# Will this change to a Trainium2 kernel pass its check?

The kernel runs 3 model parts in a row (siglip, confl, internlm) on the 8 cores of one Trainium2 chip. It is written with Tile and Bass and kept as a source tree under src/, which a build step joins into one file. The check builds it, runs it in the instruction-level simulator with the race detector on, and compares the outputs with a reference. The source before the change passes.

## The change

~~~diff
--- a/src/internlm/cache.py
+++ b/src/internlm/cache.py
@@ -4,13 +4,12 @@
     past = e.ins["internlm_k_past"].rearrange("b o s e -> (b o s) e")
     for c in chunks:
         e.stream.whole((e.il.KT[c], past[c * 1024 : c * 1024 + 1024, :].rearrange("(p j) e -> p j e", j=RUN)))
-def turn_keys(e, chunks, act_only=False):
+def turn_keys(e, chunks):
     nc, A = e.nc, e.A
     pe, dv, ac = sems(e, "pe", "dv", "ac")
     for c in chunks:
         kt, bank = e.il.KT[c], 6 + c % 2
-        by_act = act_only or c % 2
-        who = ac if by_act else dv
+        who = ac if c % 2 else dv
         with e.tc.tile_critical(done={(pe, 1): aps(e.c.ident_b) + banks(e, bank), (who, 1): [kt[:], *banks(e, bank)]}):
             ps = A.bf(bank, 8, 128)
             for j in range(RUN):
@@ -18,7 +17,7 @@
             op.then_inc(pe, 1)
             dst = kt[:].rearrange("p b (j a) -> p j b a", j=RUN)
             src = ps.rearrange("p j (b a) -> p j b a", b=8)
-            if by_act:
+            if c % 2:
                 nc.scalar.wait_ge(pe, 1)
                 nc.scalar.copy(dst, src).then_inc(ac, 1)
             else:
--- a/src/schedule.py
+++ b/src/schedule.py
@@ -58,7 +58,8 @@
     cf_qkv.qkv(e)
     cf_attn.attention(e)
     cf_proj.window(e)
-    keep_warm(e, 7, 12)
+    cache.turn_keys(e, range(0, 3))
+    keep_warm(e, 5, 4)
     cf_proj.project(e)
     e.stream.after(e.cf.mixr)
     cf_load.weights_ffn2(e)
@@ -70,21 +71,22 @@
     conv.taps(e)
     conv.finish(e)
     cf_ffn.norm_second(e)
-    cache.turn_keys(e, range(0, 5))
+    cache.turn_keys(e, range(3, 8))
     sg_ffn.turned(e)
     sg_ffn.send(e)
     il_qkv.merge(e, range(0, 4))
     e.stream.after(e.cf.hall1)
     cache.load_values(e, range(3, 4))
     cf_ffn.second(e)
-    cache.turn_keys(e, range(5, 11))
+    cache.turn_keys(e, range(8, 15))
     cf_ffn.total(e)
     e.stream.after(e.cf.recv2)
     sg_ffn.store(e)
     cf_out.output(e)
     cf_out.turned(e)
     il_qkv.merge(e, range(4, 8))
-    cache.turn_keys(e, range(11, 16), act_only=True)
+    cache.turn_keys(e, range(15, 16))
+    keep_warm(e, 5, 9)
 def internlm(e):
     il_qkv.qkv(e)
     cf_out.send(e)
@@ -93,7 +95,7 @@
     il_attn.scores(e)
     il_attn.mix(e)
     il_out.residual(e)
-    keep_warm(e, 7, 18)
+    keep_warm(e, 7, 12)
     il_out.output(e)
 def run(e):
     siglip(e)
~~~

## Review

The diff adds a call of cache.turn_keys for chunks 0 to 2 before cf_proj.project in src/schedule.py, gives the later calls new ranges, and changes keep_warm calls. This read starts at the schedule hunks: which calls stand around the moved turn_keys?

~~~text
$ cat -n src/schedule.py | sed -n '1,80p'
1	from src.common import consts
2	from src.common.order import keep_warm
3	from src.confl import attn as cf_attn, conv, ffn as cf_ffn, load as cf_load, out as cf_out, proj as cf_proj, qkv as cf_qkv
4	from src.internlm import attn as il_attn, cache, load as il_load, out as il_out, qkv as il_qkv
5	from src.siglip import attn as sg_attn, ffn as sg_ffn, load as sg_load, norm_in, proj as sg_proj, qkv as sg_qkv
6	def siglip(e):
7	    sg_load.first(e)
8	    e.pid_dve, e.pid_pool = e.nc.vector.partition_id(), e.nc.gpsimd.partition_id()
9	    keep_warm(e, 5, 14)
10	    norm_in.norm_in(e)
11	    sg_load.vectors(e)
12	    sg_load.weights(e)
13	    cf_load.rows(e)
14	    il_load.rows(e)
15	    consts.edges(e)
16	    cf_load.weights_ffn1(e)
17	    sg_qkv.qkv(e)
18	    sg_attn.attention(e)
19	    sg_proj.residual_in(e)
20	    sg_ffn.prepare(e)
21	    keep_warm(e, 6, 18)
22	    e.stream.after(e.sg.mixr)
23	    cache.load_keys(e, range(0, 8))
24	    sg_proj.project(e)
25	    cf_load.vectors(e)
26	    il_load.vectors(e)
27	    cf_load.rotary(e)
28	    cf_ffn.prepare(e, "f1", e.cf.f1up, 6)
29	    e.stream.after(e.sg.hall1)
30	    cf_load.weights_qkv(e)
31	    cache.load_values(e, range(0, 2))
32	    cf_load.diagonals(e, range(0, 1))
33	    keep_warm(e, 7, 6)
34	    sg_ffn.up(e)
35	    cf_load.diagonals(e, range(1, 2))
36	    sg_ffn.down(e)
37	    cf_qkv.prepare(e)
38	    keep_warm(e, 6, 5)
39	    sg_ffn.total(e)
40	def confl(e):
41	    cf_ffn.norm_first(e)
42	    cf_load.diagonals(e, range(2, 5))
43	    keep_warm(e, 7, 22)
44	    e.stream.after(e.cf.hall1)
45	    cf_load.weights_out(e)
46	    il_load.angles(e)
47	    cf_ffn.first(e)
48	    cf_load.diagonals(e, range(5, 8))
49	    keep_warm(e, 6, 8)
50	    cf_ffn.total(e)
51	    cf_qkv.normed(e)
52	    cf_qkv.halo(e)
53	    keep_warm(e, 7, 12)
54	    e.stream.after(e.cf.hall1)
55	    cf_load.weights_pw1(e, 0)
56	    cf_load.weights_pw1(e, 1)
57	    cf_load.weights_pw2(e)
58	    cf_qkv.qkv(e)
59	    cf_attn.attention(e)
60	    cf_proj.window(e)
61	    keep_warm(e, 7, 12)
62	    cf_proj.project(e)
63	    e.stream.after(e.cf.mixr)
64	    cf_load.weights_ffn2(e)
65	    cache.load_keys(e, range(8, 16))
66	    conv.gate(e)
67	    il_load.weights_qkv(e)
68	    cache.load_values(e, range(2, 3))
69	    cf_ffn.prepare(e, "f2", e.cf.f2up, 0)
70	    conv.taps(e)
71	    conv.finish(e)
72	    cf_ffn.norm_second(e)
73	    cache.turn_keys(e, range(0, 5))
74	    sg_ffn.turned(e)
75	    sg_ffn.send(e)
76	    il_qkv.merge(e, range(0, 4))
77	    e.stream.after(e.cf.hall1)
78	    cache.load_values(e, range(3, 4))
79	    cf_ffn.second(e)
80	    cache.turn_keys(e, range(5, 11))
~~~

The lines show load_keys(0..7) at line 23, load_keys(8..15) at line 65, window at line 60 and project at line 62; the diff puts the new first turn_keys between these two. What keep_warm touches was not shown. This read follows the diff into src/internlm/cache.py: which banks, tiles, engines and semaphores does turn_keys use?

~~~text
$ cat -n src/internlm/cache.py | sed -n '1,60p'
1	from src.common.order import aps, banks, sems
2	CHUNKS, RUN = 16, 8
3	def load_keys(e, chunks):
4	    past = e.ins["internlm_k_past"].rearrange("b o s e -> (b o s) e")
5	    for c in chunks:
6	        e.stream.whole((e.il.KT[c], past[c * 1024 : c * 1024 + 1024, :].rearrange("(p j) e -> p j e", j=RUN)))
7	def turn_keys(e, chunks, act_only=False):
8	    nc, A = e.nc, e.A
9	    pe, dv, ac = sems(e, "pe", "dv", "ac")
10	    for c in chunks:
11	        kt, bank = e.il.KT[c], 6 + c % 2
12	        by_act = act_only or c % 2
13	        who = ac if by_act else dv
14	        with e.tc.tile_critical(done={(pe, 1): aps(e.c.ident_b) + banks(e, bank), (who, 1): [kt[:], *banks(e, bank)]}):
15	            ps = A.bf(bank, 8, 128)
16	            for j in range(RUN):
17	                op = nc.tensor.transpose(ps[:, j, :], kt[:, j, :], e.c.ident_b[:])
18	            op.then_inc(pe, 1)
19	            dst = kt[:].rearrange("p b (j a) -> p j b a", j=RUN)
20	            src = ps.rearrange("p j (b a) -> p j b a", b=8)
21	            if by_act:
22	                nc.scalar.wait_ge(pe, 1)
23	                nc.scalar.copy(dst, src).then_inc(ac, 1)
24	            else:
25	                nc.vector.wait_ge(pe, 1)
26	                nc.vector.tensor_copy(dst, src).then_inc(dv, 1)
27	def load_values(e, chunks):
28	    past = e.ins["internlm_v_past"].rearrange("b o s e -> s (b o) e")
29	    e.stream.whole(*[(e.il.V[c], past[:, c * 32 : c * 32 + 32, :]) for c in chunks])
~~~

This grep, from the names in the diff and line 2 of src/schedule.py, asks where keep_warm, sems, banks and aps are defined, and where il.KT is placed and used across src.

~~~text
$ grep -rnE 'def (keep_warm|sems|banks|aps|bf|f32|whole|after)\b|\bKT\b|"KT' src
src/internlm/attn.py:12:        (pe, 2): aps(*s.KT, s.qT, s.st, e.c.ident_f) + banks(e, 5, 6), (ac, 3): aps(s.pf, s.small) + banks(e, 6),
src/internlm/attn.py:17:            op = nc.tensor.matmul(ps[:, :, b], lhsT=s.KT[b // 8][:, b % 8, :], rhs=s.qT[:, :, b], start=True, stop=True)
src/internlm/plan.py:1:from src.common.arena import ACT, BF, CONST, F32, KT, MID, W_A, W_B, W_C
src/internlm/plan.py:9:    **{f"KT{c}": (KT + 2048 * c, [128, 8, 128], BF) for c in range(16)},
src/internlm/cache.py:6:        e.stream.whole((e.il.KT[c], past[c * 1024 : c * 1024 + 1024, :].rearrange("(p j) e -> p j e", j=RUN)))
src/internlm/cache.py:11:        kt, bank = e.il.KT[c], 6 + c % 2
src/common/arena.py:10:KT = 96832
src/common/arena.py:30:    def f32(self, b, *shape):
src/common/arena.py:32:    def bf(self, b, *shape):
src/common/stream.py:14:    def whole(self, *items):
src/common/stream.py:23:    def after(self, tile):
src/common/order.py:11:def sems(e, *names):
src/common/order.py:20:def keep_warm(e, bank, n):
src/common/order.py:24:def aps(*tensors):
src/common/order.py:26:def banks(e, *numbers):
~~~

The cache lines show turn_keys transposing into bank 6 + c % 2 on nc.tensor and copying back over KT[c] on nc.scalar or nc.vector; the grep places keep_warm, sems, aps and banks in src/common/order.py. Hazards to decide: banks 6 and 7 shared with a live tile, KT bytes shared with a live tile, semaphore counts, queue order. What do sems, banks, aps and keep_warm do there?

~~~text
$ cat -n src/common/order.py | sed -n '1,50p'
1	from concourse import mybir
2	AF = mybir.ActivationFunctionType
3	SEMS = {
4	    "pe": "PE", "ss": "PE scores", "tt": "PE turned", "pv": "PE mixes", "fp": "PE fill",
5	    "dv": "DVE", "mx": "DVE maxima", "ev": "DVE evacuations", "mo": "DVE mixes",
6	    "ac": "ACT", "pp": "ACT exponentials", "ea": "ACT evacuations", "fe": "ACT fill",
7	    "po": "Pool",
8	}
9	def allocate(tc):
10	    return {n: tc.alloc_semaphore(n) for n in SEMS}
11	def sems(e, *names):
12	    return [e.sem[n] for n in names]
13	def table(e, func):
14	    return e.nc.scalar.activation(e.c.scrap[:, 1:2], e.c.scrap[:, 0:1], func)
15	def busy(e, bank, n):
16	    ones = e.c.ones_b
17	    for _ in range(n):
18	        op = e.nc.tensor.matmul(e.A.f32(bank, 512), lhsT=ones[:], rhs=ones[:, 0:1].to_broadcast([128, 512]), start=True, stop=True)
19	    return op
20	def keep_warm(e, bank, n):
21	    pe = e.sem["pe"]
22	    with e.tc.tile_critical(done={(pe, 1): [e.c.ones_b[:], *banks(e, bank)]}):
23	        busy(e, bank, n).then_inc(pe, 1)
24	def aps(*tensors):
25	    return [t[:] for t in tensors]
26	def banks(e, *numbers):
27	    return [e.A.bank[b][:] for b in numbers]
~~~

The lines show keep_warm writing a whole bank under a pe count of 1, and tile_critical listing tiles and banks for each count. From the constant KT = 96832 at src/common/arena.py:10, the open hazards include bytes that KT[c] shares with others and banks held across the moved calls. Where do the regions of the arena begin, and how are the banks made?

~~~text
$ cat -n src/common/arena.py | sed -n '1,60p'
1	from concourse import mybir
2	BF, F32 = mybir.dt.bfloat16, mybir.dt.float32
3	SIZE = {BF: 2, F32: 4}
4	BASE = 16512
5	TOTAL = 212_800
6	CONST = 0
7	W_A = 6144
8	W_B = 55872
9	W_C = 72256
10	KT = 96832
11	MID = 129600
12	ACT = 160320
13	def nbytes(shape, dtype):
14	    n = SIZE[dtype]
15	    for d in shape[1:]:
16	        n *= d
17	    return n
18	class Arena:
19	    def __init__(self, nc):
20	        self.nc, self.placed = nc, {}
21	        self.slab = nc.alloc_sbuf_tensor("slab", [128, TOTAL + 32], mybir.dt.uint8)
22	        self.bank = [nc.alloc_psum_tensor(f"bank{i}", [128, 512], F32) for i in range(8)]
23	    def place(self, name, shape, dtype, offset):
24	        end = offset + nbytes(shape, dtype)
25	        assert offset % 32 == 0 and end <= TOTAL, (name, offset, end)
26	        self.placed[name] = (offset, end)
27	        return self.nc.alloc_sbuf_tensor_at(name, list(shape), dtype, offset=BASE + offset)
28	    def place_all(self, plan, prefix=""):
29	        return Placed({k: self.place(prefix + k, s, d, o) for k, (o, s, d) in plan.items()})
30	    def f32(self, b, *shape):
31	        return view(self.bank[b][:], shape)
32	    def bf(self, b, *shape):
33	        return view(self.bank[b][:].bitcast(BF), shape)
34	class Placed:
35	    def __init__(self, tensors):
36	        self.__dict__.update(tensors)
37	        for k, t in tensors.items():
38	            if k[-1].isdigit() and k.rstrip("0123456789") + "0" in tensors:
39	                self.__dict__.setdefault(k.rstrip("0123456789"), []).append(t)
40	def view(ap, shape):
41	    n = 1
42	    for d in shape:
43	        n *= d
44	    ap = ap[:, 0:n]
45	    if len(shape) == 1:
46	        return ap
47	    names = "abcd"[: len(shape)]
48	    return ap.rearrange(f"p ({' '.join(names)}) -> p {' '.join(names)}", **dict(zip(names, shape)))
~~~

The arena puts KT at 96832 and MID at 129600, so sixteen tiles of 2048 bytes fill exactly that span (96832 + 16 x 2048 = 129600); the banks are eight PSUM tensors of 512 F32. From KT and W_C in src/common/arena.py: which plan entries are placed on KT, on W_C or close below it, and may thus share bytes with KT[0] to KT[15]?

~~~text
$ grep -rnE '\bKT [+*-]|\(KT\b|W_C\b|\(W_B \+ [1-9][0-9]{4}' src
src/internlm/plan.py:1:from src.common.arena import ACT, BF, CONST, F32, KT, MID, W_A, W_B, W_C
src/internlm/plan.py:8:    "wo": (W_C + 16384, [128, 16, 256], BF),
src/internlm/plan.py:9:    **{f"KT{c}": (KT + 2048 * c, [128, 8, 128], BF) for c in range(16)},
src/common/arena.py:9:W_C = 72256
src/confl/plan.py:1:from src.common.arena import ACT, BF, CONST, F32, MID, W_A, W_B, W_C
src/confl/plan.py:5:    "rows2": (W_C + 22528, [128, 128], BF),
src/confl/plan.py:17:    "wqkv": (W_C, [128, K, 384], BF),
src/confl/plan.py:18:    "wo": (W_C + 6144, [128, K, 1024], BF),
src/confl/plan.py:22:    "f2up": (W_C, [128, K, 512], BF),
src/confl/plan.py:23:    "f2down": (W_C + 8192, [128, 4, 1024], BF),
~~~

The entries found leave wo ending at 72256 + 16384 + 8192 = 96832, the start of KT, so it stops at the border; confl and siglip entries placed from other bases were not excluded. From plan entries of that form: which tiles of the plans, with their offsets and shapes, could lie across 96832 to 129600?

~~~text
$ grep -rnE '\((W_A|W_B|MID|CONST|ACT|[A-Z_]+)?( ?[+-] ?)?[0-9a-z_* +]*, \[[0-9A-Z]+.*\], (BF|F32)|^[A-Z_, ]+ = ' src
src/main.py:12:ALL = ("core_a", "core_b", "hbm")
src/main.py:13:TRANSFERS = 38
src/internlm/config.py:1:D, B, S, DH = 2048, 128, 128, 128
src/internlm/config.py:2:EPS, SCALE = 1e-6, 0.088388348
src/internlm/config.py:3:SHARDS = {
src/internlm/attn.py:5:OP, AF, AX = mybir.AluOpType, mybir.ActivationFunctionType, mybir.AxisListType
src/internlm/plan.py:2:PLAN = {
src/internlm/plan.py:3:    "rows": (MID + 11520, [128, 128], BF),
src/internlm/plan.py:4:    "cols": (CONST + 5952, [128, 16], F32),
src/internlm/plan.py:5:    "cos": (CONST + 1824, [128, 64], BF),
src/internlm/plan.py:6:    "sin": (CONST + 1952, [128, 64], BF),
src/internlm/plan.py:7:    "wqkv": (W_A + 32768, [128, 16, 512], BF),
src/internlm/plan.py:8:    "wo": (W_C + 16384, [128, 16, 256], BF),
src/internlm/plan.py:9:    **{f"KT{c}": (KT + 2048 * c, [128, 8, 128], BF) for c in range(16)},
src/internlm/plan.py:10:    **{f"V{c}": (W_A + 8192 * c, [128, 32, 128], BF) for c in range(4)},
src/internlm/plan.py:11:    "z": (ACT, [128, 8, 128], BF),
src/internlm/plan.py:12:    "sq": (ACT + 2048, [128, 8, 128], BF),
src/internlm/plan.py:13:    "small": (ACT + 4096, [128, 128], F32),
src/internlm/plan.py:14:    "qr": (ACT + 8704, [128, 3, 128], F32),
src/internlm/plan.py:15:    "t1": (ACT + 10240, [128, 3, 128], F32),
src/internlm/plan.py:16:    "t2": (ACT + 11776, [128, 3, 128], F32),
src/internlm/plan.py:17:    "vb": (ACT + 13824, [128, 128], BF),
src/internlm/plan.py:18:    "qT": (ACT + 14080, [128, 2, 128], BF),
src/internlm/plan.py:19:    "st": (ACT + 14592, [128, 2, 128], F32),
src/internlm/plan.py:20:    "pf": (ACT + 15616, [128, 2, 128], F32),
src/internlm/plan.py:21:    "pb": (ACT + 16640, [128, 2, 128], BF),
src/internlm/plan.py:22:    "PT": (ACT + 17152, [128, 2, 128], BF),
src/internlm/plan.py:23:    "pdiag": (ACT + 17664, [128, 2, 128], BF),
src/internlm/plan.py:24:    "mixT": (ACT + 18176, [128, 256], BF),
src/internlm/plan.py:25:    "mall": (ACT + 18688, [128, 8, 256], BF),
src/internlm/plan.py:26:    "xres": (ACT + 22784, [128, 256], BF),
src/internlm/plan.py:27:    "own": (ACT + 23296, [128, 2, 128], BF),
src/internlm/plan.py:28:    "y2": (ACT + 24832, [128, 256], BF),
src/internlm/plan.py:29:    "yall": (W_B + 4096, [128, 8, 256], BF),
src/internlm/plan.py:30:    **{f"w{k}": (W_B + 8192 + 1024 * k, [128, 512], BF) for k in range(8)},
src/internlm/plan.py:31:    "tmp": (MID + 25600, [128, 2, 512], F32),
src/internlm/plan.py:33:ARRIVALS = ("mall", "yall")
src/internlm/cache.py:2:CHUNKS, RUN = 16, 8
src/internlm/qkv.py:3:OP, AF, AX = mybir.AluOpType, mybir.ActivationFunctionType, mybir.AxisListType
src/internlm/out.py:3:OP = mybir.AluOpType
(208 lines in all)
~~~

The printed part of that list shows internlm entries outside KT's span, except KT itself; the rest of 208 lines was cut off. The order matters more: line 23 loads KT[0..7] ahead of every turn, and line 65 loads KT[8..15] ahead of the turns of chunks 8 to 15, so each turn follows the load of its own keys in the schedule. Next, from banks(e, bank) in turn_keys: which code of src/confl/attn.py holds bank 5, 6 or 7 across the new calls?

~~~text
$ grep -rnE 'banks\(|A\.(f32|bf)\(|A\.bank|tile_critical|busy\(|keep_warm|common\.attn|^def ' src/confl/attn.py
12:            ps = A.bf(5, 4, 2, DH)
18:def attention(e):
30:        "fill": {(fill.pe, 1): aps(s.vT, e.c.ident_b) + banks(e, 5), (fill.sem, 1): aps(s.v) + banks(e, 5)},
~~~

The lines of src/confl/attn.py show bank 5 in the fill, at line 12 and line 30; no tile_critical stands in that file, so the section is opened elsewhere. This read follows that hit: which engines, banks and done lists does attention use?

~~~text
$ cat -n src/confl/attn.py | sed -n '1,50p'
1	from src.common import attn
2	from src.common.order import aps, banks, sems
3	from src.confl.config import DH, PAD, WW
4	class Fill:
5	    v_ready = 1
6	    def __init__(self, e):
7	        self.e = e
8	        self.pe, self.sem = sems(e, "fp", "fe")
9	    def __call__(self, i):
10	        nc, s, A = self.e.nc, self.e.cf, self.e.A
11	        if i == 3:
12	            ps = A.bf(5, 4, 2, DH)
13	            for t in range(4):
14	                op = nc.tensor.transpose(ps[:, t, :, :].rearrange("p h e -> p (h e)"), s.vT[:, t * 128 : (t + 1) * 128], self.e.c.ident_b[:])
15	            op.then_inc(self.pe, 1)
16	            nc.scalar.wait_ge(self.pe, 1)
17	            nc.scalar.copy(s.v[:, :, :, 0:DH], ps).then_inc(self.sem, 1)
18	def attention(e):
19	    nc, s = e.nc, e.cf
20	    nc.gpsimd.memset(s.v[:, :, :, DH : DH + 1], 1.0)
21	    nc.gpsimd.memset(s.PT[:, :, :, 0:PAD], 1.0)
22	    nc.gpsimd.memset(s.PT[:, :, :, 512 + PAD :], 1.0)
23	    q, k = [s.q0[:], s.q1[:]], [s.k[:], s.k[:]]
24	    fill = Fill(e)
25	    def send(h, n):
26	        return [(0, WW, s.mixs[0:WW, 4 * n : 4 * n + 4, h * DH : (h + 1) * DH])]
27	    windows = [(4 + w // 4, w % 4, 4, 64 * w, WW) for w in range(8)]
28	    tensors = {
29	        "qk": [s.q0, s.q1, s.k], "small": s.small, "send": [s.mixs],
30	        "fill": {(fill.pe, 1): aps(s.vT, e.c.ident_b) + banks(e, 5), (fill.sem, 1): aps(s.v) + banks(e, 5)},
31	    }
32	    attn.attention(e, "cf_attn", q, k, s.v, s.P, s.PT, s.small[:, 0:8], s.small[:, 16:32], send, DH, PAD, windows, fill, tensors)
33	    e.X.scatter(s.mixr[:], s.mixs[:])
~~~

The lines show attention ending in e.X.scatter into mixr, windows given as (4 + w // 4, ...) and bank 5 listed under the fill semaphores fp and fe; its section is in src.common attn, imported at line 1. Hazards still open: bank 6 or 7 kept by the mixes, and a done entry that leaves a bank unguarded. Which banks, engines and counts does that section list?

~~~text
$ cat -n src/common/attn.py | sed -n '14,85p'
14	        h, t = divmod(i, 4)
15	        if i >= 2:
16	            nc.tensor.wait_ge(pp, i - 1)
17	        nc.tensor.matmul(A.f32(i % 2, 512), lhsT=q[h][:, t * 128 : (t + 1) * 128], rhs=k[h], start=True, stop=True).then_inc(ss, 1)
18	    def maximum(i):
19	        nc.vector.wait_ge(ss, i + 1)
20	        nc.vector.tensor_reduce(nm[:, i : i + 1], A.f32(i % 2, 512), axis=AX.X, op=OP.max, negate=True).then_inc(mx, 1)
21	    def exponent(i):
22	        nc.scalar.wait_ge(mx, i + 1)
23	        if i >= 3:
24	            nc.scalar.wait_ge(tt, i - 2)
25	        nc.scalar.activation(P[:, i % 3, :], A.f32(i % 2, 512), AF.Exp, bias=nm[:, i : i + 1]).then_inc(pp, 1)
26	    def turn(i):
27	        nc.tensor.wait_ge(pp, i + 1)
28	        if i >= 2:
29	            nc.tensor.wait_ge(ev, on_dve(i - 2))
30	            nc.tensor.wait_ge(ea, (i - 1) // 4)
31	        pt = A.bf(2 + i % 2, 4, 128)
32	        for kt in range(4):
33	            op = nc.tensor.transpose(pt[:, kt, :], P[:, i % 3, kt * 128 : (kt + 1) * 128], e.c.ident_b[:])
34	        op.then_inc(tt, 1)
35	    def empty(i):
36	        h, t = divmod(i, 4)
37	        dst, src = PT[:, h, :, pad + t * 128 : pad + (t + 1) * 128], A.bf(2 + i % 2, 4, 128)
38	        if i % 4 == 3:
39	            nc.scalar.wait_ge(tt, i + 1)
40	            nc.scalar.copy(dst, src).then_inc(ea, 1)
41	        else:
42	            nc.vector.wait_ge(tt, i + 1)
43	            nc.vector.tensor_copy(dst, src).then_inc(ev, 1)
44	    def mix(h):
45	        nc.tensor.wait_ge(ev, on_dve(4 * h + 3))
46	        nc.tensor.wait_ge(ea, h + 1)
47	        nc.tensor.wait_ge(fl, fill.v_ready)
48	        for n, (bank, part, parts, first, w) in enumerate(windows):
49	            ps = A.f32(bank + len(groups) * h, parts, dh + 1)[0:w, part, :]
50	            for kt in range(4):
51	                op = nc.tensor.matmul(ps, lhsT=PT[:, h, kt, first : first + w], rhs=v[:, kt, h, :], start=kt == 0, stop=kt == 3)
52	            if (n + 1) % per == 0:
53	                op.then_inc(pv, 1)
54	    def finish(h):
55	        for n, bank in enumerate(groups):
56	            g = len(groups) * h + n
57	            parts = windows[n * per][2]
58	            ps, d = A.f32(bank + len(groups) * h, parts, dh + 1)[0:width], den[0:width, g * per : (g + 1) * per]
59	            nc.vector.wait_ge(pv, g + 1)
60	            nc.vector.reciprocal(d, ps[:, :, dh]).then_inc(mo, 1)
61	            nc.vector.wait_ge(mo, 2 * g + 1)
62	            rows = send(h, n)
63	            for j, (lo, hi, out) in enumerate(rows):
64	                part = d[lo:hi].unsqueeze(2).to_broadcast([hi - lo, per, dh])
65	                op = nc.vector.tensor_tensor(out, ps[lo:hi, :, 0:dh], part, OP.mult)
66	            op.then_inc(mo, 1)
67	    done = {
68	        (pv, 2 * len(groups)): aps(PT, v) + banks(e, 4, 5, 6, 7),
69	        (ss, 8): aps(*tensors["qk"]) + banks(e, 0, 1), (tt, 8): aps(P, e.c.ident_b) + banks(e, 2, 3), (mx, 8): aps(tensors["small"]) + banks(e, 0, 1),
70	        (pp, 8): aps(P, tensors["small"]) + banks(e, 0, 1), (ev, 6): aps(PT) + banks(e, 2, 3), (ea, 2): aps(PT) + banks(e, 2, 3),
71	        (mo, 4 * len(groups)): aps(tensors["small"], *tensors["send"]) + banks(e, 4, 5, 6, 7),
72	        **tensors["fill"],
73	    }
74	    with e.tc.tile_critical(done=done):
75	        for i in range(2):
76	            score(i)
77	            maximum(i)
78	        exponent(0)
79	        for i in range(8):
80	            fill(i)
81	            if i + 1 < 8:
82	                exponent(i + 1)
83	            if i + 2 < 8:
84	                score(i + 2)
85	                maximum(i + 2)
~~~

The section lists banks 4 to 7 under pv and mo, and mo comes from nc.vector after the last read in finish, so those banks are named as released after the mixes. The new calls stand between cf_proj.window and cf_proj.project: does either, in src/confl/proj.py, keep a result in bank 5, 6 or 7 across that gap?

~~~text
$ cat -n src/confl/proj.py | sed -n '1,60p'
1	from concourse import bass, mybir
2	from src.common import norm, proj
3	from src.confl.config import COL2, K, PAD, W, WW
4	from src.confl.ffn import vec
5	OP = mybir.AluOpType
6	def window(e):
7	    nc, s = e.nc, e.cf
8	    bo = vec(s, "b_o")
9	    pid = e.pid_pool
10	    nc.gpsimd.tensor_tensor(s.xw[:, :, PAD : PAD + W], s.xf[:], norm.spread(bo, W), OP.add)
11	    left = s.halo[:, bass.ds(pid, 1), :, PAD : 2 * PAD].rearrange("p a k t -> p (a k) t")
12	    right = s.halo[:, bass.ds(pid + 2, 1), :, 0:PAD].rearrange("p a k t -> p (a k) t")
13	    nc.gpsimd.tensor_tensor(s.xw[:, :, 0:PAD], left, norm.spread(bo, PAD), OP.add)
14	    nc.gpsimd.tensor_tensor(s.xw[:, :, PAD + W : WW], right, norm.spread(bo, PAD), OP.add)
15	def project(e):
16	    s = e.cf
17	    used = {"src": [s.mixr, s.mixT], "x": [s.xw], "cols": [s.cols2], "out": [s.xa], "copy": [s.xaw]}
18	    bv = s.cols2[:, COL2["b_v"] : COL2["b_v"] + 8]
19	    proj.project(e, K, WW, s.wo, s.xw, s.xa, s.xaw, [0, 1, 2, 3], used, recv=s.mixr[:].rearrange("p r f -> p (r f)"), bias=bv, src=s.mixT)
~~~

Window runs on nc.gpsimd and names no bank; project passes the banks [0, 1, 2, 3], so neither holds bank 5, 6 or 7 in these lines. The new keep_warm(e, 5, 9) comes after il_qkv.merge and cf_out.turned and before il_qkv.qkv: which lines of src name bank 5, 6 or 7, or place a PSUM view or list, and does any keep data across that call?

~~~text
$ grep -rnE 'banks\(e, [^)]*[567]|A\.(f32|bf)\(([5-7]|bank|b,|[a-z]+ \+)|\[[0-9, ]*[567][0-9, ]*\], used|def (merge|turned|output|send|qkv|second|total)\(|bank = |A\.bank' src
src/internlm/attn.py:10:    ps, turned = A.f32(5, 2, B), A.f32(6, 2, B)
src/internlm/attn.py:12:        (pe, 2): aps(*s.KT, s.qT, s.st, e.c.ident_f) + banks(e, 5, 6), (ac, 3): aps(s.pf, s.small) + banks(e, 6),
src/internlm/attn.py:13:        (dv, 9): aps(s.pb), (dv, 12): aps(s.st, s.pf, s.pdiag, e.c.ident_f, s.small) + banks(e, 5, 6),
src/internlm/attn.py:52:    pt, ps = A.bf(7, 2, B), A.f32(0, 2, B)
src/internlm/attn.py:54:        (pe, 2): aps(s.pb, s.vb, s.pdiag, s.PT, *s.V, e.c.ident_b) + banks(e, 0, 7), (dv, 1): aps(s.PT) + banks(e, 7), (ac, 1): aps(s.mixT) + banks(e, 0),
src/internlm/cache.py:11:        kt, bank = e.il.KT[c], 6 + c % 2
src/internlm/cache.py:15:            ps = A.bf(bank, 8, 128)
src/internlm/qkv.py:4:def merge(e, blocks):
src/internlm/qkv.py:13:def qkv(e):
src/internlm/qkv.py:34:                    op = nc.tensor.matmul(A.f32(bank, b - a), lhsT=s.z[:, k, :], rhs=s.w[k][:, a:b], start=k == 0, stop=k == 7)
src/internlm/out.py:15:def output(e):
src/common/proj.py:20:                ps = A.bf(bank[i], b - a, W)
src/common/proj.py:27:            ps = A.f32(bank[n0 + g], size, W)
src/common/proj.py:40:        ps = A.bf(bank + k0 // 8, n, W)
src/common/proj.py:52:            ps = A.bf(bank[g], size, 128)[0:W]
src/common/norm.py:14:    mean, var = A.f32(bank[0], W), A.f32(bank[1], W)
src/common/norm.py:73:    mean, var = A.f32(bank[0], W), A.f32(bank[1], W)
src/common/arena.py:22:        self.bank = [nc.alloc_psum_tensor(f"bank{i}", [128, 512], F32) for i in range(8)]
src/common/order.py:18:        op = e.nc.tensor.matmul(e.A.f32(bank, 512), lhsT=ones[:], rhs=ones[:, 0:1].to_broadcast([128, 512]), start=True, stop=True)
src/common/order.py:27:    return [e.A.bank[b][:] for b in numbers]
src/common/attn.py:49:            ps = A.f32(bank + len(groups) * h, parts, dh + 1)[0:w, part, :]
src/common/attn.py:58:            ps, d = A.f32(bank + len(groups) * h, parts, dh + 1)[0:width], den[0:width, g * per : (g + 1) * per]
src/common/attn.py:68:        (pv, 2 * len(groups)): aps(PT, v) + banks(e, 4, 5, 6, 7),
src/common/attn.py:71:        (mo, 4 * len(groups)): aps(tensors["small"], *tensors["send"]) + banks(e, 4, 5, 6, 7),
src/common/consts.py:40:    nc, ps = e.nc, e.A.bf(bank, n)
src/common/consts.py:42:    with e.tc.tile_critical(done={(pe, 1): [rows[:], e.c.ident_b[:], e.A.bank[bank][:]], (dv, 1): [cols[:], e.A.bank[bank][:]]}):
src/common/fold.py:9:    ps = A.f32(bank, len(cols))
src/common/ffn.py:37:        bank = [(0 if i % 2 else 5) + j for j in range(n)]
src/common/ffn.py:45:                    op = nc.tensor.matmul(A.f32(bank[j], 512), lhsT=w[0:rows, k, m * 128 : (m + 1) * 128], rhs=hid[k][0:rows, :], start=k == 0, stop=k == len(ks) - 1)
src/common/ffn.py:47:                dst, src = piece[:, :, j * 64 : (j + 1) * 64], A.f32(bank[j], 8, 64)
src/common/ffn.py:57:def total(e, recv, scale, xb, outs, used):
src/common/ffn.py:69:                op = nc.tensor.matmul(A.f32(bank[i], size * 64), lhsT=c.ident_b[:], rhs=piece[:, r, :], start=r == 0, stop=r == 7)
src/common/ffn.py:73:                nc.vector.scalar_tensor_tensor(o[:, m : m + size, :], A.f32(bank[i], size, 64), scale, xb[:, m : m + size, :], op0=OP.mult, op1=OP.add).then_inc(dv, 1)
src/confl/attn.py:12:            ps = A.bf(5, 4, 2, DH)
src/confl/attn.py:25:    def send(h, n):
src/confl/attn.py:30:        "fill": {(fill.pe, 1): aps(s.vT, e.c.ident_b) + banks(e, 5), (fill.sem, 1): aps(s.v) + banks(e, 5)},
src/confl/conv.py:13:    norm.ln_columns(e, s.xa, s.xaw, K, WW, vec(s, "g_c"), vec(s, "b_c"), 1, s.hw, Wide(s), [4, 5], used, AF.Sigmoid, spare=6)
src/confl/conv.py:44:        (pe, 2): aps(*s.diag, s.u) + banks(e, 6, 7), (ac, 1): aps(e.c.scrap), (ac, 3): aps(s.xm) + banks(e, 6, 7), (dv, 2): aps(s.cv) + banks(e, 6, 7),
src/confl/conv.py:49:            ps = A.f32(6 + g, 4, W)
src/confl/conv.py:63:    norm.ln_columns(e, s.cv, s.xm, K, W, vec(s, "g_dw"), vec(s, "b_dw"), 1, s.hn, s, [4, 5], used, AF.Silu, spare=6, dve_only=True)
(64 lines in all)
~~~

The grep showed conv using banks 4 to 7, internlm attention banks 5, 6 and 7, and 40 of 64 lines; no line printed showed a result kept across the new keep_warm(e, 5, 9), though the bodies of merge and turned were not read.

## Verdict

1. The change turns KT[0..2] between window and project, moves chunks 5 to 7 and 11 to 14 forward, drops act_only, moves one keep_warm call from bank 7 to bank 5, adds another on bank 5 after the last turn, and lowers the count of the one before il_out.output.
2. Key data: schedule line 23 loads KT[0..7] and line 65 loads KT[8..15]. The new turns of 0..2 and 3..7 follow the first, those of 8..14 and 15 the second; each chunk is still turned once, before the scores that read KT (internlm/attn.py 12 and 17).
3. Bytes: KT[c] is at 96832 + 2048 * c, ending at MID, 129600. The loads keep their places, so the keys held these bytes at the new times in the old order too; part of the plan list was not printed.
4. Banks: attention uses 4 to 7 through finish on nc.vector; its done list gives pv and mo for them (common/attn.py 68 and 71) and the fill's counts for bank 5 (confl/attn.py 30). turn_keys and keep_warm name their banks in tile_critical. window names no bank; project passes 0 to 3 (confl/proj.py 19).
5. Blocking: the early turns need keys loaded before line 62 and attention's release; in the lines read neither depends on project, so no cycle appears. How Tile renews pe, dv and ac between sections was not read and is open.
6. Chunk 15 is odd, so it stays on nc.scalar. The risk that weighs most is attention's mixes in banks 5 to 7; mo closes it. The bodies of merge and cf_out.turned remain open for bank 5; a pass is likely.

Forecast: passes.

## The check

~~~text
tile_stack_siglip_confl_internlm.py: 36 modules, 1601 lines
Relative error of output 0 in the simulator: 3.685e-03
Relative error of output 1 in the simulator: 5.426e-03
Relative error of output 2 in the simulator: 6.665e-03
1 passed
~~~

## What the pass rests on

The check passed with relative errors up to 6.665e-03. The safety of the early turns rests most likely on mo at src/common/attn.py line 71, which names banks 4 to 7 for nc.vector. From tile_critical in turn_keys: where does lib/concourse define it and its done argument?

~~~text
$ grep -rnE 'def tile_critical|done\b.*(dict|None|:)|\bdone\.items|in done\b' lib/concourse/tile.py
(nothing)
~~~

That pattern matched no line of lib/concourse/tile.py. The search widens to all of lib/concourse, from the same call: in which file does tile_critical stand, and where is its done argument taken up?

~~~text
$ grep -rnE 'tile_critical|done *[:=]|done\b.*semaphore' lib/concourse
(library or docs, not printed)
~~~

The hits pointed to lib/concourse/tile_rust.pyi, line 849 for tile_critical and line 854 for its done argument. This read opens those lines: what does done promise about a tile that is touched in the body?

~~~text
$ cat -n lib/concourse/tile_rust.pyi | sed -n '849,925p'
(library or docs, not printed)
~~~

Of tile_critical those lines give the signature and no promise for done. From the argument name done=, this asks the docs: what must the lists in done cover, and what waits follow from an entry?

~~~text
$ grep -rnE 'done=|done list|`done`' docs
(library or docs, not printed)
~~~

The hits pointed to docs/trainium-docs/programming-models/02-tile.md, lines 135 to 160: a tile named by more than one key counts as done once all of their values have been reached, and a left-out tensor has its own rule at line 160. This read asks: if a bank stays under pv and leaves the mo entry, does a later writer still wait for the mo reader?

~~~text
$ cat -n docs/trainium-docs/programming-models/02-tile.md | sed -n '135,165p'
(library or docs, not printed)
~~~

The docs also showed that code behind the section whose order depends on how the body used a listed tile is held until that tile's value. Banks 6 and 7 stay listed under pv, so the list does not leave them out. The question: does the turn's order rest on mo, when mo no longer lists banks 6 and 7?

The mo entry at src/common/attn.py line 71 tells Tile that nc.vector has finished reading the mixes in banks 6 and 7. Without these two banks there, later code on them has to wait for pv alone, which nc.tensor itself raises after its matmuls. The transposes of turn_keys, now right behind window in the schedule, can then write banks 6 and 7 while finish(1) still reads them on nc.vector. The kernel should fail with a data race; siglip's attention, if it uses the same section, may fail first in the same way.

~~~diff
--- a/src/common/attn.py
+++ b/src/common/attn.py
@@ -68,7 +68,7 @@
         (pv, 2 * len(groups)): aps(PT, v) + banks(e, 4, 5, 6, 7),
         (ss, 8): aps(*tensors["qk"]) + banks(e, 0, 1), (tt, 8): aps(P, e.c.ident_b) + banks(e, 2, 3), (mx, 8): aps(tensors["small"]) + banks(e, 0, 1),
         (pp, 8): aps(P, tensors["small"]) + banks(e, 0, 1), (ev, 6): aps(PT) + banks(e, 2, 3), (ea, 2): aps(PT) + banks(e, 2, 3),
-        (mo, 4 * len(groups)): aps(tensors["small"], *tensors["send"]) + banks(e, 4, 5, 6, 7),
+        (mo, 4 * len(groups)): aps(tensors["small"], *tensors["send"]) + banks(e, 4, 5),
         **tensors["fill"],
     }
     with e.tc.tile_critical(done=done):
~~~

Data race: the race detector likely reports a RaceCondition on bank6 or bank7 between a write on nc.tensor and a read on nc.vector in finish, in the confl or the siglip part.

~~~text
tile_stack_siglip_confl_internlm.py: 36 modules, 1601 lines
E   concourse.bass_interp.WorkerRaceCondition: Worker process crashed during simulation: 1 (exit code 1), 2 (exit code 1), 3 (exit code 1), 4 (exit code 1), 5 (exit code 1), 6 (exit code 1), 7 (exit code 1), 8 (exit code 1)
E   Worker 1 raised bass_rust.PsumBankConflict: PSUM bank conflict (core 0): PE WRITE(bank6) and the earlier DVE READ(bank6) both use PSUM bank 6, partitions 0-31, and nothing orders them: the earlier instruction is DVE instruction #296 and engine PE is only synchronized with DVE instructions through #291. Two engines may not access one 2048-byte PSUM bank within the same 32-partition quadrant at the same time, reads included and whether or not their bytes overlap (here partitions 0-77 on DVE and 0-127 on PE): the bank is one single-ported RAM per partition and the hardware does not arbitrate. On trn2 the NEFF runs to completion and NRT reports TRAINIUM_NC_ERROR_TYPE_PSUM_COLLISION (NRT_EXEC_COMPLETED_WITH_ERR, code 1004), a colliding read can return corrupted data and a colliding Activation or DVE write is mostly dropped; measured for every pairing of a PE write, an Activation read or write and a DVE read or write in one block, clean across quadrants and across banks. Order the two with a semaphore wait, or put them on different banks. (neuron-cc's scheduler fences such pairs, in a 
E   Prior Instruction I-2276 : DVE Reciprocal wait:S[pv]>=5 out=[dt.float32@timed_kernel/cf_small_210_set+24:[[64, 78], [1, 4]]] in=[dt.float32@bank6_set+64:[[512, 78], [65, 4]]]  update:S[mo]++1 layer=timed_kernel
E   Current Instruction I-2300 :  PE Matmult wait:S[pv]>=6 out=[dt.bfloat16@bank6_set:[[1024, 128], [1, 128]]] in=[dt.bfloat16@timed_kernel/ident_b_94_set:[[128, 128], [1, 128]], dt.bfloat16@timed_kernel/il_KT0_238_set:[[1024, 128], [1, 128]]] start_tensor_calc=True stop_tensor_calc=True is_transpose=True tile_size=(128, 128) tile_position=(0, 0)  layer=timed_kernel
E   Prior READ AP: PhysicalAccessPattern(ap=[[512, 78], [65, 4]], offset=64, dtype=dt.float32, dynamic_ap_info=None, memref='bank6', memsetref='bank6_set', shape_register=None, bass_ap=None)
E   Current WRITE AP: PhysicalAccessPattern(ap=[[1024, 128], [1, 128]], offset=0, dtype=dt.bfloat16, dynamic_ap_info=None, memref='bank6', memsetref='bank6_set', shape_register=None, bass_ap=None)
E   Prior Instruction Traceback:
E     File "test_sim_stack_siglip_confl_internlm.py", line 1161, in test_tile_stack_siglip_confl_internlm
E       _rtest()
E     File "test_sim_stack_siglip_confl_internlm.py", line 867, in test_tile_stack_siglip_confl_internlm
E       _ret = tile_stack_siglip_confl_internlm_kernel(tc, ins, outs)
E     File "src/main.py:36, in tile_stack_siglip_confl_internlm_kernel
E       schedule__run(e)
E     File "src/schedule.py:102, in schedule__run
E       schedule__confl(e)
E     File "src/schedule.py:59, in schedule__confl
E       confl_attn__attention(e)
E     File "src/confl/attn.py:32, in confl_attn__attention
E       common_attn__attention(e, "cf_attn", q, k, s.v, s.P, s.PT, s.small[:, 0:8], s.small[:, 16:32], send, confl_config__DH, confl_config__PAD, windows, fill, tensors)
E     File "src/common/attn.py:96, in common_attn__attention
E       finish(1)
E     File "src/common/attn.py:60, in finish
E       nc.vector.reciprocal(d, ps[:, :, dh]).then_inc(mo, 1)
E   Current Instruction Traceback:
E     File "test_sim_stack_siglip_confl_internlm.py", line 1161, in test_tile_stack_siglip_confl_internlm
E       _rtest()
E     File "test_sim_stack_siglip_confl_internlm.py", line 867, in test_tile_stack_siglip_confl_internlm
E       _ret = tile_stack_siglip_confl_internlm_kernel(tc, ins, outs)
E     File "src/main.py:36, in tile_stack_siglip_confl_internlm_kernel
E       schedule__run(e)
E     File "src/schedule.py:102, in schedule__run
E       schedule__confl(e)
E     File "src/schedule.py:61, in schedule__confl
E       internlm_cache__turn_keys(e, range(0, 3))
E     File "src/internlm/cache.py:16, in internlm_cache__turn_keys
E       op = nc.tensor.transpose(ps[:, j, :], kt[:, j, :], e.c.ident_b[:])
E   (The other workers' errors are in this exception's `raised`, and on stderr.)
1 failed
~~~

## Why

In src/schedule.py the first turn_keys call now directly follows cf_proj.window, and its transposes on PE write banks 6 and 7, which confl's attention used before. In src/common/attn.py, DVE reads those banks in finish and raises mo; the done entry for mo at line 71 lists them, and so does the entry for pv, which PE raises. With banks 6 and 7 taken from the mo entry alone, the changed kernel failed: worker 1's PsumBankConflict shows the KT0 transpose, waiting for pv>=6, unordered against finish(1)'s reciprocal on bank 6. The runs do not isolate bank 7, the key loads, the later turns or the keep_warm calls on bank 5. In these runs, attention's banks 6 and 7 listed under both pv and mo went with a pass, and listed under pv alone with an unordered write on bank 6.

Read before the verdict: src/schedule.py:1-80, src/internlm/cache.py:1-60, src/common/order.py:1-50, src/common/arena.py:1-60, src/confl/attn.py:1-50, src/common/attn.py:14-85, src/confl/proj.py:1-60.
